# Will this change to a Trainium2 kernel pass its check?

The kernel runs 3 model parts in a row (wan, longf, mobilellm) on the 8 cores of one Trainium2 chip. It is written with Tile and Bass and kept as a source tree under src/, which a build step joins into one file. The check builds it, runs it in the instruction-level simulator with the race detector on, and compares the outputs with a reference. The source before the change passes.

## The change

~~~diff
--- a/src/common/lines.py
+++ b/src/common/lines.py
@@ -16,6 +16,8 @@
         self.pool, self.sp = Line(nc.gpsimd, sem["pool"]), Line(nc.sync, sem["sp"])
     def finish(self, line, *tensors, n=None):
         self.done.setdefault((line.sem, line.n if n is None else n), []).extend(t[:] for t in tensors)
+    def claim(self, line, *tensors):
+        line.engine.clobber_nop([line.engine.lower_ap(t[:]) for t in tensors])
     def touch(self, line, *banks):
         for bank in banks:
             self.touched[line.sem, bank // 2] = line.n
--- a/src/common/stream.py
+++ b/src/common/stream.py
@@ -1,23 +1,23 @@
 from src.common.arena import RING_SLOTS, SLOT_BYTES
+PIECE, WHOLE = 512, None
+LONG = 1537
 class Load:
-    def __init__(self, name, shape, parts, whole=False):
+    def __init__(self, name, shape, parts, piece=PIECE):
         size = 2
         for d in shape:
             size *= d
         assert size <= SLOT_BYTES, (name, size)
-        self.name, self.shape, self.parts, self.whole = name, shape, parts, whole
-PIECE = 512
-WHOLE = 1537
-def pieces(dst, src):
+        self.name, self.shape, self.parts, self.piece = name, shape, parts, piece
+def pieces(dst, src, piece):
     n = dst.shape[-1]
-    parts = -(-n // PIECE)
-    if parts == 1 or n % parts or n >= WHOLE:
+    parts = -(-n // (piece or n))
+    if parts == 1 or n % parts or n >= LONG:
         return [(dst, src)]
     size = n // parts
     at = (slice(None),) * (len(dst.shape) - 1)
     return [(dst[(*at, slice(i * size, (i + 1) * size))], src[(*at, slice(i * size, (i + 1) * size))]) for i in range(parts)]
-def block(name, src, shape, whole=False):
-    return Load(name, shape, lambda view: [(view, src)], whole)
+def block(name, src, shape, piece=PIECE):
+    return Load(name, shape, lambda view: [(view, src)], piece)
 class Stream:
     def __init__(self, kit, loads):
         self.nc, self.slots, self.loads = kit.nc, kit.sb.ring, loads
@@ -36,7 +36,7 @@
     def issue(self, count=0):
         i = self.issued
         load = self.loads[i]
-        for dst, src in (piece for pair in load.parts(self.view(i)) for piece in ([pair] if load.whole else pieces(*pair))):
+        for dst, src in (piece for pair in load.parts(self.view(i)) for piece in pieces(*pair, load.piece)):
             self.nc.sync.dma_start(out=dst, in_=src).then_inc(self.sems[i % RING_SLOTS], 16)
             count += 16
         self.issued += 1
--- a/src/longf/down.py
+++ b/src/longf/down.py
@@ -73,14 +73,14 @@
                 dve.after(act, ready)
             divided.append(divide(kit, s, x, h))
         affine(kit, s, lambda j: sb["m_ys"][:, j, :], 56, divided[0], slice(0, C.MAIN))
-        for line in (act, dve):
-            s.finish(line, sb["m_ys"])
+        s.finish(act, sb["m_ys"])
     def rms(self):
         kit, s, sb, (pe, dve, act) = self.kit, self.s, self.kit.sb, (self.s.pe, self.s.dve, self.s.act)
         dve.after(act)
         dve.after(dve)
         square, p = sb["l_zs"][:, 0, :, 0:C.MAIN], kit.bank(2)[0:1, 0:C.MAIN]
         pe.after(dve, dve.did(kit.nc.vector.tensor_tensor(out=square, in0=sb["m_ys"][:], in1=sb["m_ys"][:], op=ALU.mult)))
+        s.finish(dve, sb["m_ys"])
         for i, j in enumerate((*range(C.KT), *range(3))):
             last = kit.nc.tensor.matmul(p, lhsT=sb["ones_sq"][:, 0:1], rhs=square[:, j, :], start=i == 0, stop=i == C.KT + 2)
         act.after(pe, pe.did(last))
@@ -90,12 +90,12 @@
     def turn(self):
         kit, s, sb, (pe, dve, act) = self.kit, self.s, self.kit.sb, (self.s.pe, self.s.dve, self.s.act)
         for j in range(C.KT):
-            affine_block(kit, s, sb["l_yx"][:, j, :], sb["l_zn"][:, j, C.MAIN:C.OWN], 56 + j, 62 + j)
-        for bank, src, rows in ((0, sb["m_ys"], C.MAIN), (1, sb["l_yx"], EXTRA)):
-            if bank:
-                pe.after(dve)
+            affine_block(kit, s, sb["l_yt"][:, j, :], sb["l_zn"][:, j, :], 56 + j, 62 + j)
+        pe.after(dve)
+        for bank, lo, hi in ((0, 0, C.MAIN), (1, C.MAIN, C.OWN)):
+            rows = hi - lo
             for j in range(C.KT):
-                last = kit.nc.tensor.transpose(kit.bank16(bank)[0:rows, 128 * j:128 * j + 128], src[:, j, :], sb["ident"][:])
+                last = kit.nc.tensor.transpose(kit.bank16(bank)[0:rows, 128 * j:128 * j + 128], sb["l_yt"][:, j, lo:hi], sb["ident"][:])
             n = pe.did(last)
             if bank:
                 dve.after(pe, n)
@@ -128,9 +128,9 @@
     d.norm()
     d.rms()
     d.turn()
-    s.finish(s.dve, sb["y1x"], sb["l_yx"], sb["l_zs"], sb["l_zn"], sb["l_x1"], sb["l_x2"], sb["l_st"], sb["l_vecs"], sb["m_ys"], sb["ones_sq"])
+    s.finish(s.dve, sb["y1x"], sb["l_yt"], sb["l_zs"], sb["l_zn"], sb["l_x1"], sb["l_x2"], sb["l_st"], sb["l_vecs"], sb["ones_sq"])
     s.finish(s.act, sb["y1"], sb["l_zs"], sb["l_zn"], sb["l_x1"], sb["l_x2"], sb["l_st"], sb["l_vecs"], sb["eps5"], sb["eps6"], sb["l_hid"])
-    s.finish(pe, sb["l_hid"], sb["l_zs"], sb["m_ys"], sb["l_yx"], sb["ident"], sb["ones_sq"], *kit.ps)
+    s.finish(pe, sb["l_hid"], sb["l_zs"], sb["l_yt"], sb["ident"], sb["ones_sq"], *kit.ps)
 def rows_of(kit, whole, r):
     at = 128 + C.MAIN * r
     return [(whole[at:at + C.MAIN, :], kit.sb["y1"][:]), (whole[EXTRA * r:EXTRA * r + EXTRA, :], kit.sb["y1x"][:])]
--- a/src/longf/output.py
+++ b/src/longf/output.py
@@ -35,6 +35,8 @@
 def run(kit, s):
     nc, sb, pe, dve, act = kit.nc, kit.sb, s.pe, s.dve, s.act
     nc.scalar.preload_act_table_set(RSQRT_SET)
+    s.claim(dve, sb["x2g"], sb["y0_hi"], sb["l_st"], sb["l_x1"], sb["l_zn"], sb["l_x1t1"], sb["l_x2"])
+    s.claim(act, sb["l_zs"], sb["l_st"], sb["l_x1t0"], sb["l_hid"], sb["m_ys"], sb["m_rs"])
     own = down.Own(kit, s, 1)
     own.part(0, 0, W.HT)
     own.add(0)
--- a/src/longf/plan.py
+++ b/src/longf/plan.py
@@ -11,6 +11,6 @@
     ("l_x1", [128, KT, OWN], F32, "l_o", "l_down"), ("l_x2", [128, KT, OWN], F32, "l_o", "l_down"), ("l_st", [128, 4, OWN], F32, "l_o", "l_down"),
     ("l_zs", [128, 2, KT, OWN], BF, "l_o", "l_down"), ("l_zn", [128, KT, OWN], BF, "l_o", "l_down"),
     *((f"l_x1t{j}", [128, 3, OWN], BF, "l_o", "l_down") for j in range(2)), ("l_hid", [128, HT, OWN], BF, "l_o", "l_down"),
-    ("l_yx", [128, KT, OWN - MAIN], BF, "l_o", "l_down"), ("y1", [MAIN, D], BF, "l_o", "m_up"), ("y1x", [OWN - MAIN, D], BF, "l_o", "m_up"),
+    ("l_yt", [128, KT, OWN], BF, "l_o", "l_down"), ("y1", [MAIN, D], BF, "l_o", "m_up"), ("y1x", [OWN - MAIN, D], BF, "l_o", "m_up"),
 ]
 
--- a/src/longf/weights.py
+++ b/src/longf/weights.py
@@ -1,5 +1,5 @@
 from src.common.base import ds
-from src.common.stream import Load, block
+from src.common.stream import WHOLE, Load, block
 from src.longf.config import D, GROUPS, KT
 def loads(kit):
     ins, cols, out = kit.ins, ds(kit.pid_sp % GROUPS * 128, 128), []
@@ -11,6 +11,6 @@
     w = rows(ins["longf_w_o"][:, :])
     out += [block("l_o0", w[:, 0:4, :], (4, D)), block("l_o1", w[:, 4:6, :], (2, D))]
     out += [block(f"l_up{i}", rows(ins["longf_w_up"][:, 512 * i:512 * i + 512]), (KT, 512)) for i in range(6)]
-    out += [block(f"l_down{i}", rows(ins["longf_w_down"][512 * i:512 * i + 512, :]), (4, D), True) for i in range(6)]
+    out += [block(f"l_down{i}", rows(ins["longf_w_down"][512 * i:512 * i + 512, :]), (4, D), WHOLE) for i in range(6)]
     return out
 
--- a/src/mobilellm/output.py
+++ b/src/mobilellm/output.py
@@ -11,6 +11,8 @@
     with swap(kit, [(sb["m_xr"][:], lambda t: sb["m_xo"][:, t:t + 4, :])]):
         with section(kit, "mobilellm output") as s:
             pe, dve, act = s.pe, s.dve, s.act
+            s.claim(dve, sb["m_xo"], sb["m_x1"])
+            s.claim(act, sb["m_xg"], sb["m_sq"])
             views = [s.weights(f"m_o{a}") for a in range(3)]
             def block(j, a):
                 for k in range(3):
--- a/src/mobilellm/up.py
+++ b/src/mobilellm/up.py
@@ -19,6 +19,8 @@
     nc, sb = kit.nc, kit.sb
     with section(kit, "mobilellm up") as s:
         pe, dve, act = s.pe, s.dve, s.act
+        s.claim(dve, sb["m_xrg"], sb["m_gate"], sb["m_up"], *(sb[f"m_hid{b}"] for b in range(3)))
+        s.claim(act, sb["m_sqr"], sb["m_norm"], sb["m_sg"])
         hidden, ready = Hidden(kit, s), scale(kit, s)
         s.refill(*ready[C.BLOCKS])
         squared = act.did(nc.scalar.activation(sb["m_sqr"][:], sb["m_xr"][:], ACT.Square))
--- a/src/mobilellm/weights.py
+++ b/src/mobilellm/weights.py
@@ -1,5 +1,5 @@
 from src.common.base import ds
-from src.common.stream import Load, block
+from src.common.stream import WHOLE, Load, block
 from src.mobilellm.config import HALF, KT, WIDE
 def rows(src):
     return src.rearrange("(k p) c -> p k c", p=128)
@@ -11,21 +11,21 @@
 def loads(kit):
     ins, half, out = kit.ins, kit.pid_sp % 2, []
     w, own = ins["mobilellm_w_o"], ds(half * 512, WIDE)
-    out += [block(f"m_o{a}", w[:, own].rearrange("(g q) c -> q g c", q=192)[0:128, 3 * a:3 * a + 3, :], (3, WIDE), True) for a in range(2)]
+    out += [block(f"m_o{a}", w[:, own].rearrange("(g q) c -> q g c", q=192)[0:128, 3 * a:3 * a + 3, :], (3, WIDE), WHOLE) for a in range(2)]
     def third_heads(view):
         src = w[:, own].rearrange("(g b q) c -> b q g c", b=2, q=192)
         for b in range(2):
             yield view[64 * b:64 * b + 64, :, :], src[b, 128:192, :, :]
-    out.append(Load("m_o2", (3, WIDE), third_heads, True))
+    out.append(Load("m_o2", (3, WIDE), third_heads, WHOLE))
     def hidden(k):
         at = half * 512 + 128 * k if k < 5 else half * -640 + 640 + 128 * (k - 5)
         def parts(view):
             for a, name in enumerate(("gate", "up")):
                 yield view[:, a, :], ins[f"mobilellm_w_{name}"][ds(at, 128), :]
         return parts
-    out += [Load(f"m_up{k}", (2, HALF), hidden(k), True) for k in range(KT)]
+    out += [Load(f"m_up{k}", (2, HALF), hidden(k), 768 if k < 3 else WHOLE) for k in range(KT)]
     for name, at in (("m_send", half * -512 + 512), ("m_keep", half * 512)):
         down = rows(ins["mobilellm_w_down"][:, ds(at, WIDE)])
-        out += [block(f"{name}{i}", down[:, 4 * i:4 * i + 4, :], (4, WIDE), True) for i in range(3)]
+        out += [block(f"{name}{i}", down[:, 4 * i:4 * i + 4, :], (4, WIDE), WHOLE) for i in range(3)]
     return out
 
--- a/src/wan/cross_output.py
+++ b/src/wan/cross_output.py
@@ -11,6 +11,8 @@
     with swap(kit, [(sb[f"h2_oth{c}"][:], sb[f"h2{c}"][:]) for c in range(3)]):
         with section(kit, "wan cross output") as s:
             pe, dve, act = s.pe, s.dve, s.act
+            s.claim(dve, sb["x2"], sb["x2_h"])
+            s.claim(act, *(sb[f"h2{c}"] for c in range(3)))
             ends = wide(kit, s, "co", list(range(C.KT)), lambda k: sb[f"cmix{k // 4}"][:, k % 4, :], hold=True, bias=False)
             warm(kit, s, 6, 8)
             st, x2 = sb["stat"][:, 0:21], sb["x2"][:]
--- a/src/wan/output.py
+++ b/src/wan/output.py
@@ -8,6 +8,8 @@
     nc, sb = kit.nc, kit.sb
     with section(kit, "wan output") as s:
         pe, dve, act = s.pe, s.dve, s.act
+        s.claim(dve, sb["x1"], sb["x1_b"])
+        s.claim(act, *(sb[f"x1_t{c}"] for c in range(3)))
         ends = wide(kit, s, "o", ORDER, lambda k: block(kit, k), True, 4)
         s.refill(pe, ends[0])
         for c in range(3):
--- a/src/wan/weights.py
+++ b/src/wan/weights.py
@@ -1,5 +1,5 @@
 from src.common.base import ds
-from src.common.stream import Load, block
+from src.common.stream import WHOLE, Load, block
 from src.wan.config import D, G, HALF, UP_BLOCKS
 def loads(kit):
     ins, out = kit.ins, []
@@ -14,13 +14,13 @@
     w_o = ins["wan_w_o"][:, :].rearrange("(g h p) c -> p g h c", h=3, p=128)
     out += [block(f"w_o{i}", w_o[:, i % 2 * 2:i % 2 * 2 + 2, i // 2, :], (2, D)) for i in range(6)]
     for name in ("cq", "co"):
-        out += [block(f"w_{name}{i}", rows(ins[f"wan_w_{name}"], 2 * i, 2), (2, D), True) for i in range(6)]
+        out += [block(f"w_{name}{i}", rows(ins[f"wan_w_{name}"], 2 * i, 2), (2, D), WHOLE) for i in range(6)]
     for b, (c, n) in enumerate(UP_BLOCKS):
         out += [block(f"w_up{b}_{i}", rows(ins["wan_w_up"], 6 * i, 6)[:, :, c:c + n], (6, n)) for i in range(2)]
     w = ins["wan_w_down"]
     for half in range(2):
         cols = slice(half * HALF, (half + 1) * HALF)
-        out += [block(f"w_down{half}_{i}", rows(w, 4 * i, 4)[:, :, cols], (4, HALF), True) for i in range(4)]
+        out += [block(f"w_down{half}_{i}", rows(w, 4 * i, 4)[:, :, cols], (4, HALF), WHOLE) for i in range(4)]
         last = lambda view, cols=cols: [(view[:, 0, :], w[2048:2176, cols]), (view[64:128, 1, :], w[2176:2240, cols])]
         out.append(Load(f"w_down{half}_4", (2, HALF), last))
     assert all(isinstance(x, Load) for x in out)
~~~

## Review

The diff adds a claim method to src/common/lines.py that emits clobber_nop on an engine, and it splits the finish of m_ys in src/longf/down.py. Starting from the first hunk: how do finish, done and the section's end turn these records into releases and waits in src/common/lines.py?

~~~text
$ cat -n src/common/lines.py | sed -n '1,75p'
1	from contextlib import contextmanager
2	class Line:
3	    def __init__(self, engine, sem):
4	        self.engine, self.sem, self.n = engine, sem, 0
5	    def did(self, inst, by=1):
6	        inst.then_inc(self.sem, by)
7	        self.n += by
8	        return self.n
9	    def after(self, line, n=None):
10	        self.engine.wait_ge(line.sem, line.n if n is None else n)
11	class Section:
12	    def __init__(self, kit):
13	        nc, sem = kit.nc, kit.sems
14	        self.kit, self.done, self.loaded, self.read, self.groups, self.touched = kit, {}, {}, {}, {}, {}
15	        self.pe, self.dve, self.act = Line(nc.tensor, sem["pe"]), Line(nc.vector, sem["dve"]), Line(nc.scalar, sem["act"])
16	        self.pool, self.sp = Line(nc.gpsimd, sem["pool"]), Line(nc.sync, sem["sp"])
17	    def finish(self, line, *tensors, n=None):
18	        self.done.setdefault((line.sem, line.n if n is None else n), []).extend(t[:] for t in tensors)
19	    def touch(self, line, *banks):
20	        for bank in banks:
21	            self.touched[line.sem, bank // 2] = line.n
22	    def load(self, group, tensor, parts, engine=None, reads=()):
23	        engine = engine or self.kit.nc.sync
24	        sem = self.kit.sems[group]
25	        entry = self.groups.setdefault(group, [sem, 0, []])
26	        for dst, src in parts:
27	            engine.dma_start(out=dst, in_=src).then_inc(sem, 16)
28	            entry[1] += 16
29	        entry[2] += [tensor, *reads]
30	    def weights(self, name, line=None):
31	        stream = self.kit.stream
32	        slot = stream.slot(name)
33	        if slot in self.loaded:
34	            (line or self.pe).engine.wait_ge(stream.sems[slot], self.loaded[slot])
35	        return stream.get(name)
36	    def drop(self, name, line=None, n=None, hold=False):
37	        stream, line = self.kit.stream, line or self.pe
38	        self.read[stream.slot(name)] = (line, line.n if n is None else n)
39	        stream.release(name)
40	        if not hold:
41	            self.refill()
42	    def refill(self, line=None, n=None, upto=None):
43	        stream = self.kit.stream
44	        if line:
45	            self.sp.after(line, n)
46	        while (slot := stream.free(upto)) is not None:
47	            if slot in self.read:
48	                self.sp.after(*self.read[slot])
49	            self.loaded[slot] = stream.issue(self.loaded.get(slot, 0))
50	    def prefetch(self, count):
51	        stream = self.kit.stream
52	        for _ in range(count):
53	            slot = stream.free(None)
54	            self.loaded[slot] = stream.issue()
55	    def keep(self, *names, line=None):
56	        stream, line = self.kit.stream, line or self.pe
57	        for name in names:
58	            self.read[stream.slot(name)] = (line, line.n)
59	    def close(self):
60	        stream = self.kit.stream
61	        for slot, (line, n) in self.read.items():
62	            if slot not in self.loaded:
63	                self.finish(line, stream.slots[slot], n=n)
64	        for (sem, pair), n in self.touched.items():
65	            self.done.setdefault((sem, n), []).append(self.kit.ps[pair][:])
66	        for line in (self.pe, self.dve, self.act, self.pool, self.sp):
67	            if line.n:
68	                self.done.setdefault((line.sem, line.n), [])
69	        for sem, n, tensors in self.groups.values():
70	            self.done.setdefault((sem, n), []).extend(t[:] for t in tensors)
71	        for slot, n in self.loaded.items():
72	            self.done.setdefault((stream.sems[slot], n), []).append(stream.slots[slot][:])
73	@contextmanager
74	def section(kit, name):
75	    s = Section(kit)
~~~

The lines show that finish collects tensors in done under a semaphore and count, and that close adds slots and banks. They stop before the end of section. Reading on from there: how are the records in done released, and how does the next section get its waits and counts?

~~~text
$ cat -n src/common/lines.py | sed -n '73,130p'
73	@contextmanager
74	def section(kit, name):
75	    s = Section(kit)
76	    with kit.tc.tile_critical(name=name, done=s.done):
77	        yield s
78	        s.close()
~~~

The diff renames l_yx to l_yt in src/longf/down.py and moves the second finish of m_ys into rms. From those hunks: what engine reads and writes m_ys, l_yt and l_zn in norm, rms and turn, and which waits stand between them?

~~~text
$ cat -n src/longf/down.py | sed -n '1,80p'
1	from src.common.base import ACT, ALU, RSQRT_SET
2	from src.common.norms import rsqrt_once
3	from src.longf import config as C
4	from src.longf.norm import add_up, affine, affine_block, divide, minus_mean, over, row
5	EARLY = 4
6	EXTRA = C.OWN - C.MAIN
7	class Down:
8	    def __init__(self, kit, s, hidden):
9	        self.kit, self.s, self.hidden = kit, s, hidden
10	        self.w = [s.weights(f"l_down{i}") for i in range(6)]
11	        self.ends, self.summed = {}, {}
12	    def psum(self, j):
13	        return self.kit.bank(j)[:, 0:C.OWN]
14	    def part(self, j, lo, hi):
15	        for k in range(lo, hi):
16	            if j == 0 and k == 0:
17	                self.s.pe.after(self.s.act, self.hidden[16])
18	            if j == 0 and k > 16:
19	                self.s.pe.after(self.s.act, self.hidden[k])
20	            last = self.kit.nc.tensor.matmul(self.psum(j), lhsT=self.w[k // 4][:, k % 4, 128 * j:128 * j + 128], rhs=self.kit.sb["l_hid"][:, k, :], start=k == 0, stop=k == C.HT - 1)
21	        if hi == C.HT:
22	            self.ends[j] = self.s.pe.did(last)
23	    def add(self, j):
24	        self.s.dve.after(self.s.pe, self.ends[j])
25	        if j == 0:
26	            self.s.dve.after(self.s.dve)
27	        x = self.kit.sb["l_x2"]
28	        n = self.s.dve.did(self.kit.nc.vector.tensor_tensor(out=x[:, j, :], in0=self.psum(j), in1=self.kit.sb["l_x1"][:, j, :], op=ALU.add))
29	        self.s.touch(self.s.dve, j)
30	        self.s.dve.after(self.s.dve)
31	        return n
32	    def rounded(self, lo, hi):
33	        return self.s.dve.did(self.kit.nc.vector.tensor_copy(self.kit.sb["l_zs"][:, 0, lo:hi, :], self.kit.sb["l_x2"][:, lo:hi, :]))
34	    def squared(self, lo, hi, ready):
35	        self.s.act.after(self.s.dve, ready)
36	        n = self.s.act.did(self.kit.nc.scalar.activation(self.kit.sb["l_zs"][:, 1, lo:hi, :], self.kit.sb["l_x2"][:, lo:hi, :], ACT.Square))
37	        self.summed[lo] = (n, self.rounded(lo, hi))
38	    def sums(self, lo, hi):
39	        squared, rounded = self.summed[lo]
40	        self.s.pe.after(self.s.act, squared)
41	        self.s.pe.after(self.s.dve, rounded)
42	        return add_up(self.kit, self.kit.bank(7)[:, 0:2 * C.OWN].rearrange("p (a u) -> p a u", a=2), lambda j: self.kit.sb["l_zs"][:, :, j, :], range(lo, hi))
43	    def shift(self):
44	        kit, sb, dve, mean = self.kit, self.kit.sb, self.s.dve, row(self.kit, "mean")
45	        pe, early = self.s.pe, kit.bank(6)[:, 0:C.OWN]
46	        pe.after(dve)
47	        dve.after(pe, pe.did(add_up(kit, early, lambda j: sb["l_zs"][:, 0, j, :], range(EARLY), last=EARLY - 1)))
48	        minus_mean(kit, self.s, early, 128 * EARLY)
49	        self.s.touch(dve, 6)
50	        dve.after(dve)
51	        x, x1 = sb["l_x2"], sb["l_x1"]
52	        ready = dve.did(kit.nc.vector.tensor_tensor(out=x[:, 0:EARLY, :], in0=x[:, 0:EARLY, :], in1=over(mean, EARLY), op=ALU.add))
53	        dve.did(kit.nc.vector.tensor_tensor(out=x1[:, EARLY:, :], in0=x1[:, EARLY:, :], in1=over(mean, C.KT - EARLY), op=ALU.add))
54	        dve.after(dve)
55	        self.squared(0, EARLY, ready)
56	    def norm(self):
57	        kit, s, sb, dve, act = self.kit, self.s, self.kit.sb, self.s.dve, self.s.act
58	        nc, x, both = kit.nc, sb["l_x2"], kit.bank(7)[:, 0:2 * C.OWN]
59	        total, squares = both[:, 0:C.OWN], both[:, C.OWN:2 * C.OWN]
60	        minus_mean(kit, s, total, C.D)
61	        dve.after(dve)
62	        dve.did(nc.vector.tensor_tensor(out=row(kit, "square"), in0=row(kit, "mean"), in1=row(kit, "mean"), op=ALU.mult))
63	        dve.after(dve)
64	        act.after(dve, dve.did(nc.vector.scalar_tensor_tensor(out=row(kit, "var"), in0=squares, scalar=1.0 / C.D, in1=row(kit, "square"), op0=ALU.mult, op1=ALU.subtract)))
65	        s.touch(dve, 7)
66	        ready = rsqrt_once(s, row(kit, "rstd"), row(kit, "var"), "eps5")
67	        divided = []
68	        for h in range(2):
69	            cut = slice(3 * h, 3 * h + 3)
70	            dve.did(nc.vector.tensor_tensor(out=x[:, cut, :], in0=x[:, cut, :], in1=over(row(kit, "mean"), 3), op=ALU.add))
71	            dve.after(dve)
72	            if h == 0:
73	                dve.after(act, ready)
74	            divided.append(divide(kit, s, x, h))
75	        affine(kit, s, lambda j: sb["m_ys"][:, j, :], 56, divided[0], slice(0, C.MAIN))
76	        for line in (act, dve):
77	            s.finish(line, sb["m_ys"])
78	    def rms(self):
79	        kit, s, sb, (pe, dve, act) = self.kit, self.s, self.kit.sb, (self.s.pe, self.s.dve, self.s.act)
80	        dve.after(act)
~~~

In src/common/lines.py, section lines 73-78 wrap the body in tile_critical with done, so counts restart per section. In src/longf/down.py, norm ends in affine for m_ys at line 75, whose engine is not shown there. Reading on in src/longf/down.py: what do rms, turn and the finishes write, read and record after line 78?

~~~text
$ cat -n src/longf/down.py | sed -n '78,142p'
78	    def rms(self):
79	        kit, s, sb, (pe, dve, act) = self.kit, self.s, self.kit.sb, (self.s.pe, self.s.dve, self.s.act)
80	        dve.after(act)
81	        dve.after(dve)
82	        square, p = sb["l_zs"][:, 0, :, 0:C.MAIN], kit.bank(2)[0:1, 0:C.MAIN]
83	        pe.after(dve, dve.did(kit.nc.vector.tensor_tensor(out=square, in0=sb["m_ys"][:], in1=sb["m_ys"][:], op=ALU.mult)))
84	        for i, j in enumerate((*range(C.KT), *range(3))):
85	            last = kit.nc.tensor.matmul(p, lhsT=sb["ones_sq"][:, 0:1], rhs=square[:, j, :], start=i == 0, stop=i == C.KT + 2)
86	        act.after(pe, pe.did(last))
87	        rsqrt_once(s, sb["m_rs"][:], p, "eps6", 1.0 / 1152)
88	        s.touch(act, 2)
89	        s.finish(act, sb["m_rs"])
90	    def turn(self):
91	        kit, s, sb, (pe, dve, act) = self.kit, self.s, self.kit.sb, (self.s.pe, self.s.dve, self.s.act)
92	        for j in range(C.KT):
93	            affine_block(kit, s, sb["l_yx"][:, j, :], sb["l_zn"][:, j, C.MAIN:C.OWN], 56 + j, 62 + j)
94	        for bank, src, rows in ((0, sb["m_ys"], C.MAIN), (1, sb["l_yx"], EXTRA)):
95	            if bank:
96	                pe.after(dve)
97	            for j in range(C.KT):
98	                last = kit.nc.tensor.transpose(kit.bank16(bank)[0:rows, 128 * j:128 * j + 128], src[:, j, :], sb["ident"][:])
99	            n = pe.did(last)
100	            if bank:
101	                dve.after(pe, n)
102	                dve.did(kit.nc.vector.tensor_copy(sb["y1x"][:], kit.bank16(bank)[0:rows, 0:C.D]))
103	                s.touch(dve, bank)
104	            else:
105	                act.after(pe, n)
106	                act.did(kit.nc.scalar.activation(sb["y1"][:], kit.bank16(bank)[0:rows, 0:C.D], ACT.Copy))
107	                s.touch(act, bank)
108	def run(kit, s, hidden):
109	    sb, pe, last = kit.sb, s.pe, C.KT - 1
110	    kit.nc.scalar.preload_act_table_set(RSQRT_SET)
111	    d = Down(kit, s, hidden)
112	    for j in range(EARLY):
113	        d.part(j, 0, C.HT)
114	        d.add(j)
115	        d.rounded(j, j + 1)
116	    d.part(EARLY, 0, 12)
117	    d.shift()
118	    d.part(EARLY, 12, C.HT)
119	    d.squared(EARLY, EARLY + 1, d.add(EARLY))
120	    d.part(last, 0, 12)
121	    d.sums(0, EARLY)
122	    d.part(last, 12, C.HT)
123	    d.squared(last, last + 1, d.add(last))
124	    d.sums(EARLY, EARLY + 1)
125	    s.dve.after(pe, pe.did(d.sums(last, last + 1)))
126	    for i in range(6):
127	        s.drop(f"l_down{i}", hold=True)
128	    d.norm()
129	    d.rms()
130	    d.turn()
131	    s.finish(s.dve, sb["y1x"], sb["l_yx"], sb["l_zs"], sb["l_zn"], sb["l_x1"], sb["l_x2"], sb["l_st"], sb["l_vecs"], sb["m_ys"], sb["ones_sq"])
132	    s.finish(s.act, sb["y1"], sb["l_zs"], sb["l_zn"], sb["l_x1"], sb["l_x2"], sb["l_st"], sb["l_vecs"], sb["eps5"], sb["eps6"], sb["l_hid"])
133	    s.finish(pe, sb["l_hid"], sb["l_zs"], sb["m_ys"], sb["l_yx"], sb["ident"], sb["ones_sq"], *kit.ps)
134	def rows_of(kit, whole, r):
135	    at = 128 + C.MAIN * r
136	    return [(whole[at:at + C.MAIN, :], kit.sb["y1"][:]), (whole[EXTRA * r:EXTRA * r + EXTRA, :], kit.sb["y1x"][:])]
~~~

Lines 90-107 of src/longf/down.py show that PE transposes m_ys at bank 0 before any wait on DVE and l_yx after one, and line 83 has DVE read m_ys. Hazards so far: turn's l_zn columns 0 to MAIN, the split m_ys record, l_yt's larger bytes, claim on live bytes. Line 4 imports affine from src/longf/norm.py: which engines write m_ys and l_zn there, behind which waits?

~~~text
$ cat -n src/longf/norm.py | sed -n '1,65p'
1	from src.common.base import ACT, ALU
2	from src.longf.config import KT, OWN
3	ROWS = ("mean", "rstd", "square", "var")
4	def row(kit, name):
5	    return kit.sb["l_st"][:, ROWS.index(name), :]
6	def over(x, n):
7	    return x.unsqueeze(1).to_broadcast([128, n, OWN])
8	def minus_mean(kit, s, sums, count):
9	    return s.dve.did(kit.nc.vector.tensor_scalar(out=row(kit, "mean"), in0=sums, scalar1=-1.0 / count, scalar2=None, op0=ALU.mult))
10	def add_up(kit, psum, x, blocks, first=0, last=KT - 1):
11	    for j in blocks:
12	        inst = kit.nc.tensor.matmul(psum, lhsT=kit.sb["ones_sq"][:], rhs=x(j), start=j == first, stop=j == last)
13	    return inst
14	def divide(kit, s, c, h):
15	    cut = slice(3 * h, 3 * h + 3)
16	    return s.dve.did(kit.nc.vector.tensor_tensor(out=kit.sb["l_zn"][:, cut, :], in0=c[:, cut, :], in1=over(row(kit, "rstd"), 3), op=ALU.mult))
17	def affine(kit, s, out, first, divided, slots=slice(0, OWN)):
18	    nc, vecs, zn = kit.nc, kit.sb["l_vecs"], kit.sb["l_zn"]
19	    s.act.after(s.dve, divided)
20	    for j in range(3):
21	        s.act.did(nc.scalar.activation(out(j), zn[:, j, slots], ACT.Identity, scale=vecs[:, first + j:first + j + 1], bias=vecs[:, first + 6 + j:first + 7 + j]))
22	    s.dve.after(s.dve)
23	    for j in range(3, KT):
24	        affine_block(kit, s, out(j), zn[:, j, slots], first + j, first + 6 + j)
25	    return (s.act, s.act.n), (s.dve, s.dve.n)
26	def affine_block(kit, s, out, x, gain, shift):
27	    vecs = kit.sb["l_vecs"]
28	    return s.dve.did(kit.nc.vector.tensor_scalar(out=out, in0=x, scalar1=vecs[:, gain:gain + 1], scalar2=vecs[:, shift:shift + 1], op0=ALU.mult, op1=ALU.add))
~~~

Lines 14-28 of src/longf/norm.py show ACT writing m_ys blocks 0-2, DVE blocks 3-5, and divide on DVE writing l_zn over all OWN columns. Both stream.py and plan.py in the diff depend on placement, and the diff's src/common/stream.py imports src/common/arena.py. How are the plan's tiles placed there, and by what start and end do they share bytes?

~~~text
$ cat -n src/common/arena.py | sed -n '1,70p'
1	from src.common.base import BF, F32, U8, nbytes
2	ARENA_BYTES = 206 * 1024
3	RING_SLOTS, SLOT_BYTES = 20, 6144
4	PAD = 64
5	FAR = 5
6	def round_up(n):
7	    return (n + PAD - 1) // PAD * PAD
8	def plan(rows, stages, base):
9	    for far in range(FAR, 0, -1):
10	        out = place(rows, stages, base, far)
11	        if not isinstance(out, str):
12	            return out
13	    raise AssertionError(out)
14	def place(rows, stages, base, far):
15	    at = {s: i for i, s in enumerate(stages)}
16	    size_of = lambda r: round_up(nbytes(r[1], r[2]))
17	    life = lambda r: at[r[4]] - at[r[3]] + 1
18	    todo = sorted(rows, key=lambda r: (life(r) < len(stages), -life(r) * size_of(r), r[0]))
19	    placed, out = [], {}
20	    for name, shape, dtype, first, last in todo:
21	        lo, hi, size = at[first], at[last], round_up(nbytes(shape, dtype))
22	        assert lo <= hi and name not in out, name
23	        best = None
24	        for offset in sorted({0, *(o + s for o, s, _, _ in placed), *(o - size for o, _, _, _ in placed)}):
25	            if offset < 0 or offset + size > base:
26	                continue
27	            gap = far
28	            for o, s, a, b in placed:
29	                if o < offset + size and offset < o + s:
30	                    gap = min(gap, a - hi if a > hi else lo - b)
31	            if gap > 0 and (best is None or gap > best[0]):
32	                best = (gap, offset)
33	        if not best:
34	            return f"{name}: no {size} bytes at {first}..{last}"
35	        placed.append((best[1], size, lo, hi))
36	        out[name] = (best[1], shape, dtype)
37	    return out
38	class Arena:
39	    def __init__(self, ctx, nc, rows, groups, stages):
40	        region = ctx.enter_context(nc.sbuf_tensor("arena", [128, ARENA_BYTES], U8))
41	        base = nc.lookup_mloc(region).addr
42	        self.ring = [
43	            nc.alloc_sbuf_tensor_at(f"ring{i}", [128, SLOT_BYTES // 2], BF, offset=base + i * SLOT_BYTES)
44	            for i in range(RING_SLOTS)
45	        ]
46	        at, self.of, named = RING_SLOTS * SLOT_BYTES, {}, {r[0]: r for r in rows}
47	        for group in groups:
48	            size = 0
49	            for name in group:
50	                _, shape, dtype, _, _ = named.pop(name)
51	                self.of[name] = nc.alloc_sbuf_tensor_at(name, list(shape), dtype, offset=base + at)
52	                size = max(size, round_up(nbytes(shape, dtype)))
53	            at += size
54	        for name, (offset, shape, dtype) in plan(list(named.values()), stages, ARENA_BYTES - at).items():
55	            self.of[name] = nc.alloc_sbuf_tensor_at(name, list(shape), dtype, offset=base + at + offset)
56	        self.ps = [ctx.enter_context(nc.psum_tensor(f"ps{i}", [128, 1024], F32)) for i in range(4)]
57	    def __getitem__(self, name):
58	        return self.of[name]
~~~

Lines 20-36 of src/common/arena.py keep tiles apart where their stage ranges meet, so l_yt is placed by the same rule from l_o to l_down. The record lines.py:76 passes as done is still unexplained. What do lib and docs say of tile_critical, its done argument and clobber_nop, the call that the diff's claim makes?

~~~text
$ grep -rnE 'def tile_critical|clobber_nop|done: |done=|class .*[Cc]ritical|critical_done' lib/concourse
(library or docs, not printed)
~~~

The grep pointed to tile_rust.pyi lines 849-854 for tile_critical with done, to 1127 for boundary instructions, and to bass_primitives_rust.pyi line 180 for clobber_nop. Reading tile_critical first: which waits guard the section's entry, on which engine, and what does an engine's first access or a done record release?

~~~text
$ cat -n lib/concourse/tile_rust.pyi | sed -n '845,915p'
(library or docs, not printed)
~~~

Those stub lines give tile_critical's signature and not its ordering rule, so the entry question stays unanswered. Line 849 and the diff's claim name the two calls. Which pages in docs explain which engine waits for what inside a section with done, and how a clobber_nop counts?

~~~text
$ grep -rnE 'done=|clobber_nop|first (use|access|touch|instruction)|critical.*(wait|engine)|wait.*critical' docs
(library or docs, not printed)
~~~

The results pointed to 02-tile.md lines 118-180: bodies are raw Bass, where done names one tile at more than one key, Tile takes the tile as free once each of those values has been reached, and clobber_nop, placed ahead on the same engine, names a write that no operand shows. Still open in part: on which instruction does a section with done wait, per engine?

~~~text
$ cat -n docs/trainium-docs/programming-models/02-tile.md | sed -n '135,182p'
(library or docs, not printed)
~~~

Lines 118, 147 and 153 of 02-tile.md say, for a section with done, that Tile puts no waits between one body instruction and another, that a tile named at more than one key counts as free once each of those values has been reached, and that Tile holds a body instruction for previous work on its tensors. Hazards: a claim taken as a write ahead of another engine's first access. The diff claims twelve names in src/longf/output.py, l_st on both engines: who touches each first there, behind which waits?

~~~text
$ cat -n src/longf/output.py | sed -n '1,80p'
1	from src.common.base import ACT, ALU, RSQRT_SET
2	from src.common.norms import rsqrt_once
3	from src.longf import config as C
4	from src.longf.norm import add_up, affine, affine_block, divide, minus_mean, over, row
5	from src.wan import config as W, down
6	PIECES = ((0, 3), (3, 5), (5, 6))
7	LATE = (4, 8)
8	def piece(kit, p):
9	    lo, hi = PIECES[p]
10	    return kit.bank(p)[:, 0:C.OWN * (hi - lo)].rearrange("p (f u) -> p f u", u=C.OWN)
11	def block(kit, j):
12	    p = next(p for p, (_, hi) in enumerate(PIECES) if j < hi)
13	    return piece(kit, p)[:, j - PIECES[p][0], :]
14	def matmuls(kit, s):
15	    mm, sb = kit.nc.tensor.matmul, kit.sb
16	    views = [s.weights(f"l_o{i}") for i in range(2)]
17	    one, sums, ends = sb["ones_sq"][0:1, 0:C.OWN], kit.bank(3)[:, 0:C.OWN], []
18	    add_up(kit, sums, lambda j: sb["l_xs"][:, j, :], range(C.KT), last=None)
19	    for j in range(C.KT):
20	        mm(block(kit, j), lhsT=sb["ident"][:], rhs=sb["l_xs"][:, j, :], start=j in (lo for lo, _ in PIECES), stop=False, skip_group_check=True)
21	    for part in range(2):
22	        mm(sums, lhsT=sb["l_bsum"][:, part, :], rhs=one, start=False, stop=False)
23	    for j in range(C.KT):
24	        mm(block(kit, j), lhsT=sb["l_brow"][:, 128 * j:128 * j + 128], rhs=one, start=False, stop=False, skip_group_check=True)
25	    for part in range(2):
26	        for k in range(C.GROUPS):
27	            last = mm(sums, lhsT=sb["l_ws"][:, part, k, :], rhs=sb["l_mix_all"][:, k, :], start=False, stop=part == 1 and k == C.GROUPS - 1)
28	    summed = s.pe.did(last)
29	    for lo, hi in PIECES:
30	        for j in range(lo, hi):
31	            for k in range(C.GROUPS):
32	                last = mm(block(kit, j), lhsT=views[k // 4][:, k % 4, 128 * j:128 * j + 128], rhs=sb["l_mix_all"][:, k, :], start=False, stop=k == C.GROUPS - 1, skip_group_check=True)
33	        ends.append(s.pe.did(last))
34	    return summed, ends
35	def run(kit, s):
36	    nc, sb, pe, dve, act = kit.nc, kit.sb, s.pe, s.dve, s.act
37	    nc.scalar.preload_act_table_set(RSQRT_SET)
38	    own = down.Own(kit, s, 1)
39	    own.part(0, 0, W.HT)
40	    own.add(0)
41	    own.empty(0)
42	    own.part(1, 0, LATE[0])
43	    summed, ends = matmuls(kit, s)
44	    s.refill(pe, summed, "m_up3")
45	    own.part(1, *LATE)
46	    s.keep(*own.names)
47	    x, squares, total = sb["l_x1"], sb["l_zs"], kit.bank(4)[:, 0:C.OWN]
48	    dve.after(pe, summed)
49	    minus_mean(kit, s, kit.bank(3)[:, 0:C.OWN], C.D)
50	    dve.after(dve)
51	    for p, (lo, hi) in enumerate(PIECES):
52	        dve.after(pe, ends[p])
53	        act.after(dve, dve.did(nc.vector.tensor_tensor(out=x[:, lo:hi, :], in0=piece(kit, p), in1=over(row(kit, "mean"), hi - lo), op=ALU.add)))
54	        pe.after(act, act.did(nc.scalar.activation(squares[:, 1, lo:hi, :], x[:, lo:hi, :], ACT.Square)))
55	        last = add_up(kit, total, lambda j: squares[:, 1, j, :], range(lo, hi))
56	    act.after(pe, pe.did(last))
57	    own.part(1, LATE[1], W.HT)
58	    own.add(1)
59	    own.drop(("l_qkv", "l_o0", "l_o1"), hold=True)
60	    s.refill(upto="m_up3")
61	    dve.after(act, rsqrt_once(s, row(kit, "rstd"), total, "eps5", 1.0 / C.D))
62	    divided = divide(kit, s, x, 0)
63	    divide(kit, s, x, 1)
64	    ready = affine(kit, s, lambda j: sb[f"l_x1t{j // 3}"][:, j % 3, :], 44, divided)
65	    own.empty(1)
66	    own.finish()
67	    dve.did(nc.vector.tensor_tensor(out=x[:], in0=x[:], in1=over(row(kit, "rstd"), C.KT), op=ALU.mult))
68	    dve.after(dve)
69	    for j in range(C.KT):
70	        affine_block(kit, s, x[:, j, :], x[:, j, :], 44 + j, 69 + j)
71	    s.finish(pe, sb["l_mix_all"], sb["l_xs"], sb["l_ws"], sb["l_bsum"], sb["l_brow"])
72	    return ready, {6 + c: (dve, own.emptied[c]) for c in range(2)}
~~~

Lines 47-70 of src/longf/output.py show DVE first on l_st, l_x1 and l_zn, ACT first on l_zs; affine at line 64 splits l_x1t0 and l_x1t1 by engine. x2g, y0_hi and l_hid are not shown there. Among the open points are the diff's m_ys, m_rs and l_yt: who else uses m_ys and m_rs, which stages hold them, and how large are OWN, MAIN and HALF?

~~~text
$ grep -rnE '"m_ys"|"m_rs"|"x2g"|"l_yx"|\b(OWN|MAIN|HALF|HT|KT)\b.* = |STAGES|stages = |tile_critical|\.whole|import.*(WHOLE|PIECE)|clobber' src
src/wan/down.py:51:        dve.did(nc.vector.tensor_tensor(out=sb["x2g"][:], in0=self.banks[c], in1=sb["gate5"][:, cut], op=ALU.mult))
src/wan/down.py:54:        self.emptied[c] = dve.did(nc.vector.tensor_tensor(out=self.y0[:, c * 384:(c + 1) * 384], in0=sb["x2g"][:], in1=sb["x2"][:, cut], op=ALU.add))
src/wan/down.py:60:        self.s.finish(self.s.dve, sb["x2g"], self.y0, sb["x2"], sb["gate5"])
src/wan/config.py:2:KT, HEADS, G, TILES = 12, 3, 384, 4
src/wan/config.py:5:HT = 18
src/wan/config.py:7:HALF = D // 2
src/wan/plan.py:3:STAGES = ["w_mod", "w_ln", "w_qkv", "w_attn", "w_mix", "w_o", "w_cq", "w_cross", "w_co", "w_up", "w_down", "w_out"]
src/wan/plan.py:37:    ("hid", [128, HT, 256], BF, "w_up", "l_o"), ("x2g", [128, 384], F32, "w_down", "l_o"),
src/mobilellm/config.py:1:T, D, HID, OWN, KT = 512, 1152, 3072, 64, 9
src/mobilellm/config.py:2:GROUPS, BLOCKS, WIDE, HALF = 6, 5, 640, 1536
src/mobilellm/plan.py:3:STAGES = ["m_in", "m_qkv", "m_attn", "m_o", "m_up", "m_down", "m_out"]
src/mobilellm/plan.py:8:    ("m_ys", [128, 6, OWN], BF, "l_o", "m_in"), ("m_yt", [128, 8, 6, OWN], BF, "l_down", "m_attn"),
src/mobilellm/plan.py:9:    ("m_rs", [1, OWN], F32, "l_o", "m_in"), ("m_r_all", [8, OWN], F32, "l_down", "m_attn"), ("m_rstd", [128, 4], F32, "m_qkv", "m_attn"),
src/mobilellm/enter.py:18:    pairs = [(flat(kit.sb["m_yt"], "p r"), flat(kit.sb["m_ys"], "p")), (kit.sb["m_r_all"][:], kit.sb["m_rs"][:])]
src/mobilellm/hidden.py:2:OWN, OTHER = range(C.BLOCKS), range(C.BLOCKS, C.KT)
src/schedule.py:16:FIRST, LAST = w_plan.STAGES[0], m_plan.STAGES[-1]
src/schedule.py:111:        kit.sb = Arena(ctx, nc, rows, landing.GROUPS, w_plan.STAGES + l_plan.STAGES + m_plan.STAGES)
src/common/lines.py:76:    with kit.tc.tile_critical(name=name, done=s.done):
src/common/stream.py:8:        self.name, self.shape, self.parts, self.whole = name, shape, parts, whole
src/common/stream.py:39:        for dst, src in (piece for pair in load.parts(self.view(i)) for piece in ([pair] if load.whole else pieces(*pair))):
src/longf/down.py:75:        affine(kit, s, lambda j: sb["m_ys"][:, j, :], 56, divided[0], slice(0, C.MAIN))
src/longf/down.py:77:            s.finish(line, sb["m_ys"])
src/longf/down.py:83:        pe.after(dve, dve.did(kit.nc.vector.tensor_tensor(out=square, in0=sb["m_ys"][:], in1=sb["m_ys"][:], op=ALU.mult)))
src/longf/down.py:87:        rsqrt_once(s, sb["m_rs"][:], p, "eps6", 1.0 / 1152)
src/longf/down.py:89:        s.finish(act, sb["m_rs"])
src/longf/down.py:93:            affine_block(kit, s, sb["l_yx"][:, j, :], sb["l_zn"][:, j, C.MAIN:C.OWN], 56 + j, 62 + j)
src/longf/down.py:94:        for bank, src, rows in ((0, sb["m_ys"], C.MAIN), (1, sb["l_yx"], EXTRA)):
src/longf/down.py:131:    s.finish(s.dve, sb["y1x"], sb["l_yx"], sb["l_zs"], sb["l_zn"], sb["l_x1"], sb["l_x2"], sb["l_st"], sb["l_vecs"], sb["m_ys"], sb["ones_sq"])
src/longf/down.py:133:    s.finish(pe, sb["l_hid"], sb["l_zs"], sb["m_ys"], sb["l_yx"], sb["ident"], sb["ones_sq"], *kit.ps)
src/longf/config.py:1:T, D, HID, OWN, MAIN, TILES, KT, GROUPS = 640, 768, 3072, 80, 64, 5, 6, 6
src/longf/config.py:3:HT = HID // 128
src/longf/plan.py:3:STAGES = ["l_in", "l_qkv", "l_attn", "l_o", "l_up", "l_down", "l_out"]
src/longf/plan.py:14:    ("l_yx", [128, KT, OWN - MAIN], BF, "l_o", "l_down"), ("y1", [MAIN, D], BF, "l_o", "m_up"), ("y1x", [OWN - MAIN, D], BF, "l_o", "m_up"),
~~~

The grep shows m_ys in stages l_o to m_in, with src/mobilellm/enter.py line 18 pairing it with m_yt, and OWN 80, MAIN 64, HALF 1536. The uses of m_rs and m_ys in longf are DVE and ACT work as read, apart from the PE transposes that the change moves to l_yt. Placement totals, first uses in the other claimed sections and clobber_nop's detector effect were not read. Does the check pass?

## Verdict

1. The change makes claims at section starts, frees m_ys earlier, transposes l_yt instead of m_ys, and splits m_up0 to m_up2 loads.
2. m_ys: down.py:76-77 and 131-133 released it at norm's end and at the later DVE and PE counts. Now ACT's count follows its writes (norm.py:20-21), and DVE's count follows the square at line 83, behind line 81's wait for the DVE writes. The PE read is gone, so the exchange that enter.py:18 names may read m_ys from those counts: closed.
3. l_yt: DVE writes it from l_zn, written by DVE before line 81. PE waits for DVE before both transposes, which also covers line 83. Both engines finish l_yt: closed.
4. Loads: HALF 1536 gives two pieces of 768, below 1537. issue counts each piece, and lines.py:34 and 49 use the returned count: closed.
5. Claims: by 02-tile.md:153 the nop waits for previous work on the claimed tensors. In longf/output.py, DVE is first on l_x1 and l_zn, ACT on l_zs; src/wan/down.py:51 has DVE write x2g. Loss of another engine's wait is the heaviest risk. DVE's m_ys blocks follow line 73's wait on ACT, queued behind the claim. Other sections and the detector's view of the nop remain open, likely harmless.
6. Memory: l_yt has 6*80*2 = 960 bytes per partition against 6*16*2 = 192. arena.py:20-36 separates live tiles; whether all fit is open, likely yes.

Forecast: passes.

## The check

~~~text
tile_stack_wan_longf_mobilellm.py: 49 modules, 2550 lines
Relative error of output 0 in the simulator: 2.555e-03
Relative error of output 1 in the simulator: 5.157e-03
Relative error of output 2 in the simulator: 6.198e-03
1 passed
~~~

## What the pass rests on

The changed kernel passed, which answers the question of the verdict and leaves the reason open. The diff moves PE's wait for DVE in turn, src/longf/down.py, ahead of both transposes, since both now read l_yt, written by DVE alone. This patch shortens that wait by one DVE count. Does the race detector then report PE's read of the last l_yt block?

In turn of src/longf/down.py, pe.after(dve) orders PE's transposes of l_yt behind the six affine_block writes on DVE. PE's previous wait, at the square in rms, comes before these writes, and Tile puts no waits between one instruction of a section body and another. With the count lowered by one, PE waits for blocks 0 to 4 and nothing orders block 5 with its transpose. PE works through five transposes first, so the bytes are likely written in time and the failure should be a data race, not a read of unwritten bytes.

~~~diff
--- a/src/longf/down.py
+++ b/src/longf/down.py
@@ -91,7 +91,7 @@
         kit, s, sb, (pe, dve, act) = self.kit, self.s, self.kit.sb, (self.s.pe, self.s.dve, self.s.act)
         for j in range(C.KT):
             affine_block(kit, s, sb["l_yt"][:, j, :], sb["l_zn"][:, j, :], 56 + j, 62 + j)
-        pe.after(dve)
+        pe.after(dve, dve.n - 1)
         for bank, lo, hi in ((0, 0, C.MAIN), (1, C.MAIN, C.OWN)):
             rows = hi - lo
             for j in range(C.KT):
~~~

Data race: the race detector should report a RaceCondition on l_yt between the DVE tensor_scalar that writes block 5 and the PE transpose that reads it, in the run and not at the build.

~~~text
tile_stack_wan_longf_mobilellm.py: 49 modules, 2550 lines
E   concourse.bass_interp.WorkerRaceCondition: Worker process crashed during simulation: 1 (exit code 1), 2 (exit code 1), 3 (exit code 1), 4 (exit code 1), 5 (exit code 1), 6 (exit code 1), 7 (exit code 1), 8 (exit code 1)
E   Worker 1 raised bass_rust.RaceCondition: Single-core race (core 0)
E   READ(timed_kernel/l_yt_220) without proper synchronization with prior op WRITE(timed_kernel/l_yt_220) which is DVE instruction #367, but this READ is only synchronized with DVE instructions through #366.
E   Prior Instruction I-5464 : DVE TensorScalarPtr out=[dt.bfloat16@timed_kernel/l_yt_220_set+400:[[480, 128], [1, 80]]] in=[dt.bfloat16@timed_kernel/l_zn_221_set+400:[[480, 128], [1, 80]], dt.float32@timed_kernel/l_vecs_198_set+61:[[75, 128], [1, 1]], dt.float32@timed_kernel/l_vecs_198_set+67:[[75, 128], [1, 1]]] op0=AluOpType.mult reverse0=False op1=AluOpType.add reverse1=False apply_transpose=False is_tensor_scalar_addr=False is_scalar_tensor_tensor=False is_tensor_tensor_scan=False negate_second_output=False  update:S[dve]++1 layer=timed_kernel
E   Current Instruction I-5471 :  PE Matmult out=[dt.bfloat16@ps0_set+640:[[2048, 64], [1, 128]]] in=[dt.bfloat16@timed_kernel/ident_141_set:[[128, 128], [1, 128]], dt.bfloat16@timed_kernel/l_yt_220_set+400:[[480, 128], [1, 64]]] start_tensor_calc=True stop_tensor_calc=True is_transpose=True tile_size=(128, 64) tile_position=(0, 0)  update:S[pe]++1 layer=timed_kernel
E   Prior WRITE AP: PhysicalAccessPattern(ap=[[480, 128], [1, 80]], offset=400, dtype=dt.bfloat16, dynamic_ap_info=None, memref='timed_kernel/l_yt_220', memsetref='timed_kernel/l_yt_220_set', shape_register=None, bass_ap=None)
E   Current READ AP: PhysicalAccessPattern(ap=[[480, 128], [1, 64]], offset=400, dtype=dt.bfloat16, dynamic_ap_info=None, memref='timed_kernel/l_yt_220', memsetref='timed_kernel/l_yt_220_set', shape_register=None, bass_ap=None)
E   Shadow view of prior WRITE:2176
E   Shadow view of current READ:2184
E   Prior Instruction Traceback:
E     File "test_sim_stack_wan_longf_mobilellm.py", line 1161, in test_tile_stack_wan_longf_mobilellm
E       _rtest()
E     File "test_sim_stack_wan_longf_mobilellm.py", line 867, in test_tile_stack_wan_longf_mobilellm
E       _ret = tile_stack_wan_longf_mobilellm_kernel(tc, ins, outs)
E     File "src/main.py:7, in tile_stack_wan_longf_mobilellm_kernel
E       schedule__run(tc, ins, outs)
E     File "src/schedule.py:118, in schedule__run
E       y0_hi = schedule__longf_layer(kit)
E     File "src/schedule.py:83, in schedule__longf_layer
E       longf_down__run(kit, s, hidden)
E     File "src/longf/down.py:130, in longf_down__run
E       d.turn()
E     File "src/longf/down.py:93, in turn
E       longf_norm__affine_block(kit, s, sb["l_yt"][:, j, :], sb["l_zn"][:, j, :], 56 + j, 62 + j)
E     File "src/longf/norm.py:28, in longf_norm__affine_block
E       return s.dve.did(kit.nc.vector.tensor_scalar(out=out, in0=x, scalar1=vecs[:, gain:gain + 1], scalar2=vecs[:, shift:shift + 1], op0=common_base__ALU.mult, op1=common_base__ALU.add))
E   Current Instruction Traceback:
E     File "test_sim_stack_wan_longf_mobilellm.py", line 1161, in test_tile_stack_wan_longf_mobilellm
E       _rtest()
E     File "test_sim_stack_wan_longf_mobilellm.py", line 867, in test_tile_stack_wan_longf_mobilellm
E       _ret = tile_stack_wan_longf_mobilellm_kernel(tc, ins, outs)
E     File "src/main.py:7, in tile_stack_wan_longf_mobilellm_kernel
E       schedule__run(tc, ins, outs)
E     File "src/schedule.py:118, in schedule__run
E       y0_hi = schedule__longf_layer(kit)
E     File "src/schedule.py:83, in schedule__longf_layer
E       longf_down__run(kit, s, hidden)
E     File "src/longf/down.py:130, in longf_down__run
E       d.turn()
E     File "src/longf/down.py:98, in turn
E       last = kit.nc.tensor.transpose(kit.bank16(bank)[0:rows, 128 * j:128 * j + 128], sb["l_yt"][:, j, lo:hi], sb["ident"][:])
E   caused by RuntimeError: in instruction I-5471: OpDebugInfo(OpDebugInfoData { op_name: None, tensorizer_id: None, filename: Some("tile_stack_wan_longf_mobilellm.py"), lineno: Some(818), bass_funcname: Some("longf_down__Down.turn"), kernel_name: Some("test_tile_stack_wan_longf_mobilellm:timed_kernel"), 
E   (The other workers' errors are in this exception's `raised`, and on stderr.)
1 failed
~~~

## Why

In turn of src/longf/down.py, the changed kernel has DVE write the six blocks of l_yt through affine_block, and PE transposes them behind pe.after(dve), a wait for the dve count reached with the last block. When that wait was shortened by one, the check raised RaceCondition: PE's transpose read the l_yt block at offset 400, which DVE instruction #367 writes, while it was synchronized only through #366. The change without that patch passed. These runs do not isolate the claims, the split release of m_ys, the two-piece loads of m_up0 to m_up2 or the placement of the larger l_yt. In these runs, transposes of the tile that turn fills through affine_block held behind a wait for DVE's count including its last block, and with the count one short the last block's transpose raced.

Read before the verdict: src/common/lines.py:1-75, src/common/lines.py:73-130, src/longf/down.py:1-80, src/longf/down.py:78-142, src/longf/norm.py:1-65, src/common/arena.py:1-70, lib/concourse/tile_rust.pyi:845-915, docs/trainium-docs/programming-models/02-tile.md:135-182, src/longf/output.py:1-80.
